# Will this change to a Trainium2 kernel pass its check?

The kernel runs 4 model parts in a row (lintf, samvit, mingru, tinystar) on the 8 cores of one Trainium2 chip. It is written with Tile and Bass and kept as a source tree under src/, which a build step joins into one file. The check builds it, runs it in the instruction-level simulator with the race detector on, and compares the outputs with a reference. The source before the change passes.

## The change

~~~diff
--- a/src/mingru/windows.py
+++ b/src/mingru/windows.py
@@ -26,5 +26,5 @@
     turned = bf16(p.bank[3])[:, 0 : 4 * N].rearrange("p (k r) -> p k r", k=4)
     piece = p.dve.after(m).tensor_copy(t("m.piece"), turned[:, :, 0 : C.SENT])
     low.free, twin.free, high.free, p.bank[3].free = y, s, c, piece
-    return piece, c
+    return piece
 
--- a/src/schedule.py
+++ b/src/schedule.py
@@ -17,7 +17,6 @@
 from src.samvit import plan as s_plan
 from src.samvit import scores as s_scores
 from src.tinystar import attend as t_attend
-from src.tinystar import keys as t_keys
 from src.tinystar import loads as t_loads
 from src.tinystar import mlp as t_mlp
 from src.tinystar import plan as t_plan
@@ -27,7 +26,7 @@
 def fill(p, core):
     m_own, m_late = m_loads.batches(p)
     vec, kn, vn, t_first, t_late = t_loads.batches(p, core)
-    for batches in (l_loads.batches(p), s_loads.batches(p, core), m_own, [vec, kn], m_late, t_first, [vn], t_late):
+    for batches in (l_loads.batches(p), s_loads.batches(p, core), m_own, m_late, [vec, kn], t_first, [vn], t_late):
         p.stream.add(batches)
 def run(tc, ins, outs):
     with ExitStack() as stack, tc.manual_schedule():
@@ -44,45 +43,43 @@
             p.stream.through("s.own", after=states.here)
             y = l_mlp.stage(p, l_mix.stage(p, k, states))
             rows = exchange.swap(p, "rows", t("l.pair")[:, 0, :], t("l.pair")[:, 1, :], y)
-            p.stream.through("s.down0", after=rows.here)
+            p.stream.through("s.up2", after=rows.here)
         with p.section("samvit"):
             s_attend.prepare(p)
             qk, v = s_attend.stage(p, side)
-            exchange.gather(p, "y0", p.gathered["y0"], t("l.pair")[:, 1, :], v)
             m_windows.prepare(p)
             mT = s_scores.stage(p, qk, v)
             heads = exchange.swap(p, "heads", t("s.other"), t("s.mT").rearrange("p j r -> p (j r)"), mT)
-            p.stream.through("m.gate", after=heads.here)
+            p.stream.through("m.wo", after=heads.here)
             s_mlp.early(p, mT)
             part = s_mlp.stage(p, heads)
             halves = exchange.scatter(p, "halves", t("s.halves"), t("s.part"), part, "R (m S j) c -> S (R m j) c", m=4, j=4)
-            p.stream.through("m.up", after=halves.here)
+            p.stream.through("m.gate", after=halves.here)
         with p.section("mingru"):
             m_scan.prepare(p)
-            piece, y1 = m_windows.stage(p, None)
+            piece = m_windows.stage(p, None)
             pieces = exchange.gather(p, "pieces", t("m.pieces"), t("m.piece").rearrange("p k r -> p (k r)"), piece)
-            p.stream.through("t.wv", after=pieces.here)
-            t_keys.turn(p, range(0, 8), (0, 1), t_keys.double(p))
-            warm.spin(p, 1, 7)
+            p.stream.through("m.up", after=pieces.here)
+            warm.spin(p, 1, 9)
             g = m_scan.stage(p, pieces)
             trail = exchange.scatter(p, "trail", t("m.gT"), t("m.g"), g)
-            exchange.gather(p, "y1", p.gathered["y1"], t("m.y1"), y1)
             p.stream.through("t.down", after=trail.here)
             m_mlp.early(p)
-            t_keys.turn(p, range(8, 12), (0, 1))
-            warm.spin(p, 1, 4)
+            warm.spin(p, 1, 6)
             m_mlp.stage(p, trail)
-        outputs.by_rank(p, p.outs[0], p.gathered["y0"])
-        outputs.by_fours(p, p.outs[1], p.gathered["y1"], 0, 16, 0)
         with p.section("tinystar"):
             t_query.prepare(p)
             q, kv = t_query.stage(p)
+            exchange.gather(p, "y0", p.gathered["y0"], t("l.pair")[:, 1, :], None)
+            exchange.gather(p, "y1", p.gathered["y1"], t("m.y1"), None)
             mT = t_attend.stage(p, q, *kv)
             h2 = t_mlp.project(p, mT)
             h2s = exchange.gather(p, "h2s", t("t.h2s"), t("t.h2T").rearrange("p k r -> p (k r)"), h2)
             exchange.gather(p, "y2", p.gathered["y2"], t("m.y2"), h2)
             shares = exchange.scatter(p, "shares", t("t.shares"), t("t.part"), t_mlp.stage(p, h2s), "R p (S c) -> S p R c")
             exchange.gather(p, "all", t("t.all"), t("t.y"), t_total.stage(p, shares))
+        outputs.by_rank(p, p.outs[0], p.gathered["y0"])
+        outputs.by_fours(p, p.outs[1], p.gathered["y1"], 0, 16, 0)
         outputs.by_fours(p, p.outs[2], p.gathered["y2"], 7, 3, 0)
         outputs.by_fours(p, p.outs[2], p.gathered["y2"], 0, 7, 3)
         nc.scalar.dma_start(out=p.outs[3], in_=t("t.all").rearrange("p s c -> p (s c)"))
--- a/src/tinystar/keys.py
+++ b/src/tinystar/keys.py
@@ -9,7 +9,8 @@
             src = t("t.kn")[:, b, 2 * i : 2 * i + 2, :].rearrange("p j e -> p (j e)")
             m = (lane if i == 2 else lane.quiet).transpose(dst[:, i * 128 : i * 128 + 128], src, t("ident"))
         out = t("t.kT")[:, b, :, :].rearrange("p i n -> p (i n)")
-        bank.free = p.dve.after(m).tensor_copy(out, dst) if n % 2 else p.act.after(m).copy(out, dst)
+        bank.free = p.act.after(m).copy(out, dst)
+    return bank.free
 def double(p):
     t = p.t
     return p.dve.tensor_copy(t("t.kn")[64:128, :, 5, :], t("t.kn")[0:64, :, 5, :])
--- a/src/tinystar/query.py
+++ b/src/tinystar/query.py
@@ -4,6 +4,7 @@
 from src.common.turn import bf16
 from src.common.vectors import JOINED, REPEATED, SIX, columns
 from src.tinystar import config as C
+from src.tinystar import keys
 B = C.SEQS
 def prepare(p):
     t, pool = p.t, p.pool
@@ -27,12 +28,15 @@
     return m, dst.rearrange("p (k r) -> p k r", k=6)
 def stage(p):
     t, cols = p.t, p.t("t.cols")
+    doubled = keys.double(p)
     x = t("m.y2")[:B, :]
     root = statistics(p, x, C.CHUNKS, t("stat"), t("mean"), t("root")[:, 0:1], C.EPS, None)
     xn = centred(p, t("t.xn")[:, 0:512], x, t("mean"), t("root")[:, 0:1], root)
+    old = keys.turn(p, range(0, 6), (4, 5), doubled)
     m, src = turned(p, t("t.xn")[:, 0:512], REPEATED, 0, xn)
     hT = affine(p, t("t.hT"), src, C.TILES_A, C.GAIN_A, C.BIAS_A, [m, p.cols_t])
     p.bank[0].free = hT
+    old = keys.turn(p, range(6, 12), (4, 5))
     q, qb = None, p.bank[1]
     for j in range(6):
         q = chain(p, qb.ap[:, j * B : j * B + B], cols_by(t("t.hT"), t("t.wq"), slice(j * 128, j * 128 + 128)), hT)
@@ -48,14 +52,15 @@
             dst, part = t("t.qq")[lo : lo + 64, :, first : first + 6], src[lo : lo + 64, :, :].rearrange("p k r -> p r k")
             marks.append(p.act.after(s, p.zeros).copy(dst, part) if src is swapped else p.dve.after(s, p.zeros).tensor_copy(dst, part))
     p.bank[0].free = marks
-    return marks, new_entries(p, hT)
-def new_entries(p, hT):
+    k, v = new_entries(p, hT, old)
+    return marks, ([old, k], v)
+def new_entries(p, hT, old):
     t, rows = p.t, p.t("t.rows")
     kb, vb = p.bank[2], p.bank[3]
     wk = t("t.wk").rearrange("p k a e -> p k (a e)")
     k = chain(p, kb.ap[:, 0:B], cols_by(t("t.hT"), wk, slice(0, 128)) + [bias_col(p, rows, C.ROW_K, slice(0, 128), B)], hT)
     v = chain(p, vb.ap[:B, 0:64], rows_by(t("t.hT"), t("t.wv"), slice(0, 64)) + [bias_row(p, rows, C.ROW_V, slice(0, 64), B)])
-    k = p.act.after(k).copy(t("t.kT")[64:128, :, 2, 64], kb.ap[64:128, 0:B])
+    k = p.act.after(k, old).copy(t("t.kT")[64:128, :, 2, 64], kb.ap[64:128, 0:B])
     v = p.act.after(v).copy(t("t.vnew"), vb.ap[:B, 0:64])
     kb.free = vb.free = v
     return k, p.stream.move(t("t.vn")[64:65, :, 5, :], t("t.vnew"), v)
~~~

## Review

The diff moves the key transposes of keys.turn into t_query.stage with banks (4, 5) and makes new_entries wait on the mark old. This look reads src/tinystar/query.py, named in the diff: which banks, tiles and marks do the statements around keys.turn use, and where does the new key land in t.kT?

~~~text
$ cat -n src/tinystar/query.py | sed -n '1,64p'
1	from src.common.isa import ALU, FN
2	from src.common.mm import bias_col, bias_row, chain, cols_by, rows_by
3	from src.common.norm import centred, statistics
4	from src.common.turn import bf16
5	from src.common.vectors import JOINED, REPEATED, SIX, columns
6	from src.tinystar import config as C
7	B = C.SEQS
8	def prepare(p):
9	    t, pool = p.t, p.pool
10	    parts = [(t("t.wide"), JOINED), (t("t.wide"), SIX), (t("t.tall"), [slice(0, 128)])]
11	    p.cols_t = columns(p, t("t.cols"), parts, 7, None, p.act)
12	    pool.tensor_copy(t("t.swap")[:, 0:64], t("ident")[:, 64:128])
13	    pool.tensor_copy(t("t.swap")[:, 64:128], t("ident")[:, 0:64])
14	    pool.tensor_copy(t("t.sel"), t("t.pick"))
15	    p.act.engine.preload_act_table(FN.Exp)
16	    p.zeros = [pool.memset(t("t.qq"), 0.0), pool.memset(t("t.pr")[:, :, 1, 320:384], 0.0)]
17	def affine(p, out, src, tiles, gain, bias, mark):
18	    four = p.t("t.cols")[:, tiles : tiles + 24].rearrange("p (k v) -> p k v", v=4)
19	    column = lambda v: four[:, :, v : v + 1].to_broadcast([128, 6, B])
20	    m = p.dve.after(mark).tensor_tensor(p.t("t.hf"), src, column(gain), ALU.mult)
21	    return p.dve.after(m).tensor_tensor(out, p.t("t.hf"), column(bias), ALU.add)
22	def turned(p, xn, tiles, bank, mark):
23	    dst = bf16(p.bank[bank])[:, 0 : 6 * B]
24	    for n, s in enumerate(tiles):
25	        lane = p.pe.after(mark, p.bank[bank].free)
26	        m = (lane if n == 5 else lane.quiet).transpose(dst[:, n * B : n * B + B], xn[:, s], p.t("ident")[:B, :B])
27	    return m, dst.rearrange("p (k r) -> p k r", k=6)
28	def stage(p):
29	    t, cols = p.t, p.t("t.cols")
30	    x = t("m.y2")[:B, :]
31	    root = statistics(p, x, C.CHUNKS, t("stat"), t("mean"), t("root")[:, 0:1], C.EPS, None)
32	    xn = centred(p, t("t.xn")[:, 0:512], x, t("mean"), t("root")[:, 0:1], root)
33	    m, src = turned(p, t("t.xn")[:, 0:512], REPEATED, 0, xn)
34	    hT = affine(p, t("t.hT"), src, C.TILES_A, C.GAIN_A, C.BIAS_A, [m, p.cols_t])
35	    p.bank[0].free = hT
36	    q, qb = None, p.bank[1]
37	    for j in range(6):
38	        q = chain(p, qb.ap[:, j * B : j * B + B], cols_by(t("t.hT"), t("t.wq"), slice(j * 128, j * 128 + 128)), hT)
39	    out = qb.ap[:, 0 : 6 * B].rearrange("p (k r) -> p k r", k=6)
40	    bias = cols[:, C.BIAS_Q : C.BIAS_Q + 6].rearrange("p (k a) -> p k a", a=1).to_broadcast([128, 6, B])
41	    q = p.dve.after(q).tensor_tensor(t("t.hf"), out, bias, ALU.add)
42	    q = p.dve.after(q).tensor_scalar(t("t.qT"), t("t.hf"), C.SCALE, None, ALU.mult)
43	    s = chain(p, p.bank[0].ap[:, 0 : 6 * B], [(t("t.swap"), t("t.qT").rearrange("p k r -> p (k r)"))], [q, p.bank[0].free])
44	    swapped = p.bank[0].ap[:, 0 : 6 * B].rearrange("p (k r) -> p k r", k=6)
45	    marks = []
46	    for lo, even, odd in ((0, t("t.qT"), swapped), (64, swapped, t("t.qT"))):
47	        for first, src in ((0, even), (6, odd)):
48	            dst, part = t("t.qq")[lo : lo + 64, :, first : first + 6], src[lo : lo + 64, :, :].rearrange("p k r -> p r k")
49	            marks.append(p.act.after(s, p.zeros).copy(dst, part) if src is swapped else p.dve.after(s, p.zeros).tensor_copy(dst, part))
50	    p.bank[0].free = marks
51	    return marks, new_entries(p, hT)
52	def new_entries(p, hT):
53	    t, rows = p.t, p.t("t.rows")
54	    kb, vb = p.bank[2], p.bank[3]
55	    wk = t("t.wk").rearrange("p k a e -> p k (a e)")
56	    k = chain(p, kb.ap[:, 0:B], cols_by(t("t.hT"), wk, slice(0, 128)) + [bias_col(p, rows, C.ROW_K, slice(0, 128), B)], hT)
57	    v = chain(p, vb.ap[:B, 0:64], rows_by(t("t.hT"), t("t.wv"), slice(0, 64)) + [bias_row(p, rows, C.ROW_V, slice(0, 64), B)])
58	    k = p.act.after(k).copy(t("t.kT")[64:128, :, 2, 64], kb.ap[64:128, 0:B])
59	    v = p.act.after(v).copy(t("t.vnew"), vb.ap[:B, 0:64])
60	    kb.free = vb.free = v
61	    return k, p.stream.move(t("t.vn")[64:65, :, 5, :], t("t.vnew"), v)
~~~

The lines show new_entries writing t.kT column 64 of tile 2 through p.act and returning a bare mark k; the change returns the list [old, k] and passes old to after. This grep follows after and quiet, used there: where are they defined?

~~~text
$ grep -rnE 'def (after|quiet|flat|turn|double|through|move|gather|swap|scatter|by_rank|by_fours|spin|early|statistics|centred|chain|add|section)\b' src
src/tinystar/residual.py:7:def early(p):
src/tinystar/keys.py:2:def turn(p, seqs, banks, ready=None):
src/tinystar/keys.py:13:def double(p):
src/samvit/mlp.py:12:def early(p, mT):
src/common/mm.py:1:def chain(p, out, steps, ready=None, part=None):
src/common/turn.py:4:def turn(p, src, banks, tiles, ready):
src/common/norm.py:2:def statistics(p, x, chunks, stat, mean, root, eps, ready):
src/common/norm.py:9:def centred(p, out, x, mean, root, mark):
src/common/warm.py:1:def spin(p, bank, count, after=None):
src/common/outputs.py:1:def by_rank(p, out, gathered):
src/common/outputs.py:3:def by_fours(p, out, gathered, first, count, at):
src/common/stream.py:14:    def add(self, batches):
src/common/stream.py:16:    def through(self, name, after=None):
src/common/stream.py:36:    def move(self, dst, src, ready):
src/common/lanes.py:17:    def after(self, *marks):
src/common/exchange.py:20:def gather(p, name, every, mine, ready):
src/common/exchange.py:22:def scatter(p, name, out, mine, ready, pattern="R p S f -> S p R f", **sizes):
src/common/exchange.py:24:def swap(p, name, theirs, mine, ready):
src/common/program.py:25:    def section(self, name):
src/mingru/mlp.py:13:def early(p):
~~~

The grep puts after at src/common/lanes.py:17, without showing how it treats lists. This look reads that file: does a mark waited on by its own engine produce a semaphore wait or nothing, does after flatten a nested list, and what does quiet leave out?

~~~text
$ cat -n src/common/lanes.py | sed -n '1,60p'
1	EPOCH = [0]
2	class Mark:
3	    def __init__(self, sem, count):
4	        self.sem, self.count, self.epoch = sem, count, EPOCH[0]
5	class Quiet:
6	    def __init__(self, lane):
7	        self.lane = lane
8	    def __getattr__(self, op):
9	        return lambda *args, **how: self.lane.issue(op, False, args, how)
10	class Lane:
11	    def __init__(self, name, engine, sem):
12	        self.name, self.engine, self.sem = name, engine, sem
13	        self.quiet = Quiet(self)
14	        self.begin()
15	    def begin(self):
16	        self.count, self.covered, self.seen, self.touched = 0, True, {}, {}
17	    def after(self, *marks):
18	        for m in marks:
19	            if isinstance(m, (list, tuple)):
20	                self.after(*m)
21	            elif m is not None and m.epoch == EPOCH[0] and self.seen.get(id(m.sem), 0) < m.count:
22	                self.engine.wait_ge(m.sem, m.count)
23	                self.seen[id(m.sem)] = m.count
24	        return self
25	    def issue(self, op, marked, args, how):
26	        for a in (*args, *how.values()):
27	            tensor = getattr(a, "tensor", None)
28	            if tensor is not None and tensor.name not in self.touched:
29	                self.touched[tensor.name] = a
30	        inst = getattr(self.engine, op)(*args, **how)
31	        self.covered = marked
32	        if not marked:
33	            return None
34	        inst.then_inc(self.sem, 1)
35	        self.count += 1
36	        return Mark(self.sem, self.count)
37	    def __getattr__(self, op):
38	        return lambda *args, **how: self.issue(op, True, args, how)
~~~

The same grep puts gather at line 20, scatter at 22 and swap at 24 of src/common/exchange.py, and the diff passes None as the ready mark of the y0 and y1 gathers. This look asks: what does a gather wait for, on which queue does it issue, and which buffers and semaphores does it use?

~~~text
$ cat -n src/common/exchange.py | sed -n '1,60p'
1	from concourse.replica_groups import get_cc_xor_peer_info
2	from src.common.isa import GROUP
3	from src.common.lanes import Mark
4	CORES_PER_NODE = 128
5	class Sent:
6	    def __init__(self, here, there):
7	        self.here, self.there = here, there
8	def _semaphores(p, name):
9	    return [p.tc.alloc_semaphore(f"{name}_{end}", fresh=True) for end in ("in", "out")]
10	def _track(p, arrived, n, dst, sent, m, src):
11	    p.foreign += [(arrived, n, dst), (sent, m, src)]
12	    return Sent(Mark(sent, m), Mark(arrived, n))
13	def _broadcast(p, name, dst, src, ready, **how):
14	    arrived, sent = _semaphores(p, name)
15	    pool = p.pool.after(ready).engine
16	    if not p.entered:
17	        how["bir_kernel_barrier"], p.entered = GROUP, True
18	    trigger = pool.remote_dma_broadcast_einops(dst, src, remote_sem=arrived, local_sem=sent, **how)
19	    return _track(p, arrived, trigger.ins.remote_sem_inc(), dst, sent, pool.remote_dma_broadcast_local_sem_inc, src)
20	def gather(p, name, every, mine, ready):
21	    return _broadcast(p, name, every, mine, ready, repeat="R p f -> S p R f")
22	def scatter(p, name, out, mine, ready, pattern="R p S f -> S p R f", **sizes):
23	    return _broadcast(p, name, out, mine, ready, rearrange=pattern, sizes=sizes or None)
24	def swap(p, name, theirs, mine, ready):
25	    arrived, sent = _semaphores(p, name)
26	    pool = p.nc.gpsimd
27	    for arm in pool.switch_core_id(n=CORES_PER_NODE):
28	        peer = get_cc_xor_peer_info(arm.logical, 4)
29	        pool.wait_ge(ready.sem, ready.count)
30	        pool.remote_dma(theirs, mine, remote_sem=arrived, local_sem=sent, pid=peer.peer_pid, routing_id=peer.peer_routing_id, dma_engine_mask=peer.peer_dma_mask)
31	    n = bin(peer.peer_dma_mask).count("1")
32	    return _track(p, arrived, n, theirs, sent, n, mine)
~~~

Lines 17 to 24 of src/common/lanes.py show nested lists flattened, a real wait on an engine's own semaphore, and marks of an older EPOCH dropped without a wait; exchange.py issues its broadcasts through p.pool, with the kernel barrier on the first one, and its swaps through p.nc.gpsimd. section was placed in src/common/program.py: what does it wait for at its end, and how are p.foreign and the banks set?

~~~text
$ cat -n src/common/program.py | sed -n '1,80p'
1	from contextlib import contextmanager
2	from src.common.arena import Arena
3	from src.common.lanes import EPOCH, Lane
4	from src.common.stream import Stream
5	class Bank:
6	    def __init__(self, ap):
7	        self.ap, self.free = ap, None
8	class Program:
9	    def __init__(self, tc, ins, outs, plan, stack):
10	        self.tc, self.nc = tc, tc.nc
11	        nc = tc.nc
12	        self.ins = {k: v[tuple(slice(None) for _ in v.shape)] for k, v in ins.items()}
13	        self.outs = [v[:, :] for v in outs]
14	        engines = dict(pe=nc.tensor, act=nc.scalar, dve=nc.vector, pool=nc.gpsimd)
15	        self.lanes = {k: Lane(k, e, tc.alloc_semaphore("lane_" + k)) for k, e in engines.items()}
16	        self.pe, self.act, self.dve, self.pool = (self.lanes[k] for k in engines)
17	        self.arena = Arena(tc, plan, stack)
18	        self.pairs = self.arena.pairs
19	        self.bank = [Bank(self.pairs[i // 2][:, i % 2, :]) for i in range(8)]
20	        self.stream = Stream(self)
21	        self.entered = False
22	    def t(self, name):
23	        return self.arena.ap(name)
24	    @contextmanager
25	    def section(self, name):
26	        done = {}
27	        EPOCH[0] += 1
28	        with self.tc.tile_critical(name=name, done=done):
29	            for lane in self.lanes.values():
30	                lane.begin()
31	            for bank in self.bank:
32	                bank.free = None
33	            self.stream.begin()
34	            self.finished, self.foreign = {}, []
35	            yield
36	            self.stream.finish(done)
37	            for sem, count, ap in self.foreign:
38	                done.setdefault((sem, count), []).append(whole(ap))
39	            for lane in self.lanes.values():
40	                assert lane.covered, f"{name}: the last instructions of {lane.name} raise nothing"
41	                if lane.count:
42	                    late = [whole(a) for n, a in lane.touched.items() if n not in self.finished]
43	                    done.setdefault((lane.sem, lane.count), []).extend(late)
44	            for tensor, mark in self.finished.values():
45	                done.setdefault((mark.sem, mark.count), []).append(tensor)
46	    def finish(self, ap, mark):
47	        self.finished[ap.tensor.name] = (whole(ap), mark)
48	def whole(ap):
49	    t = ap.tensor
50	    return t[tuple(slice(None) for _ in t.shape)]
~~~

Taken with the diff, exchange.py shows the gathers of l.pair and m.y1 issued with no mark when ready is None, so the tiles must outlive their sections. This grep follows the tile names in the diff: where are l.pair, m.y1, t.kn, t.kT, t.wq, m.wo, m.gate and s.up2 placed or used, and who else reads m.y1 or t.kT?

~~~text
$ grep -rnE '"(l\.pair|m\.y1|t\.kn|t\.kT|t\.vn|s\.up2|m\.wo|m\.gate|m\.up|t\.wv|t\.down|t\.wq)"|EPOCH' src
src/tinystar/query.py:38:        q = chain(p, qb.ap[:, j * B : j * B + B], cols_by(t("t.hT"), t("t.wq"), slice(j * 128, j * 128 + 128)), hT)
src/tinystar/query.py:57:    v = chain(p, vb.ap[:B, 0:64], rows_by(t("t.hT"), t("t.wv"), slice(0, 64)) + [bias_row(p, rows, C.ROW_V, slice(0, 64), B)])
src/tinystar/query.py:58:    k = p.act.after(k).copy(t("t.kT")[64:128, :, 2, 64], kb.ap[64:128, 0:B])
src/tinystar/query.py:61:    return k, p.stream.move(t("t.vn")[64:65, :, 5, :], t("t.vnew"), v)
src/tinystar/mlp.py:28:        steps = [(t("t.sel"), t("t.x1")[:, C.COLS[c]]), bias_row(p, t("t.eighth"), C.ROW_DOWN, C.COLS[c], C.TOTAL)] + [(t("t.hid")[:, j, :], t("t.down")[:, j, C.COLS[c]], hid[j], p.stream.mark("t.down")) for j in range(3)]
src/tinystar/plan.py:16:        ("t.kn", (128, 12, 6, 64), BF16),
src/tinystar/plan.py:17:        ("t.vn", (128, 12, 6, 64), BF16),
src/tinystar/plan.py:18:        ("t.kT", (128, 12, 3, 128), BF16),
src/tinystar/plan.py:21:        ("t.wq", (128, 6, 768), BF16),
src/tinystar/plan.py:23:        ("t.wv", (128, 6, 64), BF16),
src/tinystar/plan.py:28:        ("t.down", (128, 3, 768), BF16),
src/tinystar/loads.py:37:        Batch("t.kn", cache(p, core, "k", t("t.kn"))),
src/tinystar/loads.py:38:        Batch("t.vn", cache(p, core, "v", t("t.vn"))),
src/tinystar/loads.py:41:    first = [Batch("t.wq", split(t("t.wq"), "w_q")), Batch("t.wk", wk), Batch("t.wv", split(t("t.wv"), "w_v"))]
src/tinystar/attend.py:16:            m = (lane if last else lane.quiet).matmul(pair[out, half, 0:384], t("t.qq")[lo : lo + 64, b, :], t("t.kT")[lo : lo + 64, b, :, :].rearrange("p i n -> p (i n)"), start=True, stop=True)
src/tinystar/attend.py:43:            r = (lane if last else lane.quiet).matmul(out[rows, :], t("t.prT")[:n, g, j, rows], t("t.vn")[:n, b, j, :], start=j == 0, stop=j == 5)
src/tinystar/keys.py:9:            src = t("t.kn")[:, b, 2 * i : 2 * i + 2, :].rearrange("p j e -> p (j e)")
src/tinystar/keys.py:11:        out = t("t.kT")[:, b, :, :].rearrange("p i n -> p (i n)")
src/tinystar/keys.py:15:    return p.dve.tensor_copy(t("t.kn")[64:128, :, 5, :], t("t.kn")[0:64, :, 5, :])
src/samvit/mlp.py:47:    hid = up_gelu(p, t("s.hid"), t("s.h2T"), t("s.up"), t("s.cols"), C.BIAS_UP, (0, 1, 6, 7), h2, [p.stream.mark("s.up0", "s.up1", "s.up2")] * 3)
src/samvit/attend.py:21:    m = p.dve.tensor_copy(t("s.x"), t("l.pair")[:, bass.ds(side, 1), :])
src/schedule.py:46:            rows = exchange.swap(p, "rows", t("l.pair")[:, 0, :], t("l.pair")[:, 1, :], y)
src/schedule.py:51:            exchange.gather(p, "y0", p.gathered["y0"], t("l.pair")[:, 1, :], v)
src/schedule.py:55:            p.stream.through("m.gate", after=heads.here)
src/schedule.py:59:            p.stream.through("m.up", after=halves.here)
src/schedule.py:64:            p.stream.through("t.wv", after=pieces.here)
src/schedule.py:69:            exchange.gather(p, "y1", p.gathered["y1"], t("m.y1"), y1)
src/schedule.py:70:            p.stream.through("t.down", after=trail.here)
src/common/slots.py:5:    ("l.pair", (128, 2, 512), BF16),
src/common/lanes.py:1:EPOCH = [0]
src/common/lanes.py:4:        self.sem, self.count, self.epoch = sem, count, EPOCH[0]
src/common/lanes.py:21:            elif m is not None and m.epoch == EPOCH[0] and self.seen.get(id(m.sem), 0) < m.count:
src/common/program.py:3:from src.common.lanes import EPOCH, Lane
src/common/program.py:27:        EPOCH[0] += 1
src/mingru/windows.py:18:    y = p.dve.after(a).tensor_copy(t("m.y1")[:, 0:512], low.ap[:N, :])
src/mingru/windows.py:23:    xn = p.dve.after(y, s).scalar_tensor_tensor(t("m.xn"), t("m.y1")[:, 0:512], root, t("m.ga"), ALU.mult, ALU.mult)
src/mingru/windows.py:24:    c = p.act.after(c).copy(t("m.y1")[:, 512:768], high.ap[:N, 0:256])
src/mingru/mlp.py:15:    chain(p, residual(p), [(t("m.order"), t("m.y1")[:, 0:512]), bias_row(p, t("m.rows"), 0, ALL, C.ROWS)], p.bank[RESIDUAL].free, part="first")
src/mingru/mlp.py:18:    x1 = chain(p, residual(p), rows_by(t("m.gT"), t("m.wo"), ALL), [trail.there, p.stream.mark("m.wo")], part="next")
src/mingru/mlp.py:27:        for b, w in ((gb, t("m.gate")), (ub, t("m.up"))):
(46 lines in all)
~~~

The lines show a section's tensors, marks and foreign sends handed to tile_critical's done, and bank.free reset per section; t.kT is written in keys.py and query.py. The grep did not show where m.wo and m.y1 lie in memory. stream.py, placed at common/stream.py:14, governs loads: does mark wait for any batch, and what happens to a batch not passed to through?

~~~text
$ cat -n src/common/stream.py | sed -n '1,60p'
1	from src.common.lanes import Mark
2	RING = 24
3	class Batch:
4	    def __init__(self, name, loads, queue="sync"):
5	        self.name, self.loads, self.queue = name, loads, queue
6	class Stream:
7	    def __init__(self, program):
8	        self.nc = program.nc
9	        self.ring = [program.tc.alloc_semaphore(f"load{i}") for i in range(RING)]
10	        self.order, self.issued = [], 0
11	        self.begin()
12	    def begin(self):
13	        self.count, self.live, self.done = [0] * RING, {}, []
14	    def add(self, batches):
15	        self.order += batches
16	    def through(self, name, after=None):
17	        if after is not None:
18	            self.nc.sync.wait_ge(after.sem, after.count)
19	        while True:
20	            batch = self.order.pop(0)
21	            self.issue(batch)
22	            if batch.name == name:
23	                return
24	    def issue(self, batch):
25	        slot = self.issued % RING
26	        self.issued += 1
27	        engine = getattr(self.nc, batch.queue)
28	        if self.count[slot]:
29	            engine.wait_ge(self.ring[slot], self.count[slot])
30	        for dst, src in batch.loads:
31	            engine.dma_start(out=dst, in_=src).then_inc(self.ring[slot], 16)
32	        self.count[slot] += 16 * len(batch.loads)
33	        mark = self.live[batch.name] = Mark(self.ring[slot], self.count[slot])
34	        self.done += [(mark, dst) for dst, _ in batch.loads]
35	        return mark
36	    def move(self, dst, src, ready):
37	        self.nc.scalar.wait_ge(ready.sem, ready.count)
38	        mark = self.issue(Batch("move", [(dst, src)], "scalar"))
39	        self.done.append((mark, src))
40	        return mark
41	    def mark(self, *names):
42	        return [self.live.get(n) for n in names]
43	    def finish(self, done):
44	        for mark, ap in self.done:
45	            t = ap.tensor
46	            done.setdefault((mark.sem, mark.count), []).append(t[tuple(slice(None) for _ in t.shape)])
~~~

The diff reorders the batches in fill and moves the through limits. The Batch entries, seen at tinystar/loads.py:37 to 41, name the batches; this grep lists the Batch and mark lines in src/: which batches follow each other, and which of them do the stages wait on by stream.mark?

~~~text
$ grep -rnE 'Batch\(|stream\.mark|stream\.through|def batches|return .*(own|late|vec|first)' src
src/tinystar/mlp.py:12:        x1 = chain(p, out, rows_by(t("t.mT"), t("t.wo"), C.COLS[c]), [mT, p.stream.mark("t.wo")], part="next")
src/tinystar/mlp.py:25:    hid = up_gelu(p, t("t.hid"), x, t("t.up"), t("t.cols"), C.BIAS_UP, (0, 1, 2), h2s.there, [p.stream.mark("t.up")] * 3, per_bank=1)
src/tinystar/mlp.py:28:        steps = [(t("t.sel"), t("t.x1")[:, C.COLS[c]]), bias_row(p, t("t.eighth"), C.ROW_DOWN, C.COLS[c], C.TOTAL)] + [(t("t.hid")[:, j, :], t("t.down")[:, j, C.COLS[c]], hid[j], p.stream.mark("t.down")) for j in range(3)]
src/tinystar/loads.py:22:def batches(p, core):
src/tinystar/loads.py:25:    plain = lambda name, src: Batch("t." + name, [(t("t." + name), i(src).rearrange("(k p) n -> p k n", p=128))])
src/tinystar/loads.py:29:        Batch("t.vec", wide_loads([i(n) for n in C.WIDE], t("t.wide")) + tall_loads([i(n) for n in C.TALL], t("t.tall")) + [
src/tinystar/loads.py:37:        Batch("t.kn", cache(p, core, "k", t("t.kn"))),
src/tinystar/loads.py:38:        Batch("t.vn", cache(p, core, "v", t("t.vn"))),
src/tinystar/loads.py:41:    first = [Batch("t.wq", split(t("t.wq"), "w_q")), Batch("t.wk", wk), Batch("t.wv", split(t("t.wv"), "w_v"))]
src/tinystar/loads.py:42:    return *own, first, [plain("wo", "w_o"), Batch("t.up", [(t("t.up"), tiled(i("w_up")))]), plain("down", "w_down")]
src/samvit/mlp.py:23:        x1 = chain(p, out, [(other[:, k, :], t("s.far")[:, k, C.COLS[c]]) for k in range(3)], [heads.there, p.stream.mark("s.far")], part="next")
src/samvit/mlp.py:47:    hid = up_gelu(p, t("s.hid"), t("s.h2T"), t("s.up"), t("s.cols"), C.BIAS_UP, (0, 1, 6, 7), h2, [p.stream.mark("s.up0", "s.up1", "s.up2")] * 3)
src/samvit/mlp.py:50:        steps += [(t("s.hid")[:, j, :], t("s.down")[:, j, C.COLS[c]], hid[j], p.stream.mark(f"s.down{j // 6}")) for j in range(12)]
src/samvit/loads.py:5:def batches(p, core):
src/samvit/loads.py:7:    w = lambda name, src: Batch("s." + name, list(zip((t("s." + name)[:, 0:4, :], t("s." + name)[:, 4:6, :]), tiled(i(src), joined=True))))
src/samvit/loads.py:13:        Batch("s.vec", wide_loads([i(n) for n in C.WIDE], t("s.wide")) + tall_loads([i(n) for n in C.TALL], t("s.tall"))),
src/samvit/loads.py:14:        Batch("s.rows", wide_loads([i(n) for n in C.ROWS], t("s.rows"))),
src/samvit/loads.py:15:        Batch("s.hank", [(t("s.hank"), bass.AP(i("pos_bias").tensor, 384, [[1, 128], [1023, 6], [1, 128]]))]),
src/samvit/loads.py:19:        Batch("s.own", [(t("s.own"), pick(half))]),
src/samvit/loads.py:20:        Batch("s.far", [(t("s.far"), pick(1 - half))]),
src/samvit/loads.py:21:        *[Batch(f"s.up{c}", [(t("s.up")[:, 2 * c : 2 * c + 2, :], up[:, 2 * c : 2 * c + 2, :])]) for c in range(3)],
src/samvit/loads.py:22:        *[Batch(f"s.down{c}", [(t("s.down")[:, 6 * c : 6 * c + 6, :], down[:, 6 * c : 6 * c + 6, :])]) for c in range(2)],
src/schedule.py:40:            p.stream.through("l.up0")
src/schedule.py:44:            p.stream.through("s.own", after=states.here)
src/schedule.py:47:            p.stream.through("s.down0", after=rows.here)
src/schedule.py:55:            p.stream.through("m.gate", after=heads.here)
src/schedule.py:59:            p.stream.through("m.up", after=halves.here)
src/schedule.py:64:            p.stream.through("t.wv", after=pieces.here)
src/schedule.py:70:            p.stream.through("t.down", after=trail.here)
src/common/stream.py:38:        mark = self.issue(Batch("move", [(dst, src)], "scalar"))
src/common/vectors.py:13:    return [(stack[i : i + 1, : v.shape[0]], v.rearrange("(a n) -> a n", a=1)) for i, v in enumerate(vectors)]
src/mingru/mlp.py:18:    x1 = chain(p, residual(p), rows_by(t("m.gT"), t("m.wo"), ALL), [trail.there, p.stream.mark("m.wo")], part="next")
src/mingru/mlp.py:30:                m = chain(p, p.bank[b].ap[:, n * rows : n * rows + rows], [(w[:, k, j * 128 : j * 128 + 128], t("m.h2T")[:, k, :]) for k in range(4)], [h2, p.stream.mark("m.gate", "m.up"), p.bank[b].free])
src/mingru/mlp.py:35:    steps = [(t("m.hid")[:, j, :], t("m.down")[:, j, :], hid[j // 4], p.stream.mark("m.down")) for j in range(12)]
src/mingru/loads.py:4:def batches(p):
src/mingru/loads.py:6:    plain = lambda name, src: Batch("m." + name, [(t("m." + name), i(src).rearrange("(k p) n -> p k n", p=128))])
src/mingru/loads.py:7:    w = lambda name, src: Batch("m." + name, [(t("m." + name), tiled(i(src)))])
src/mingru/loads.py:9:    small = Batch("m.vec", tall_loads([i("b_u"), i("b_f")], t("m.vec")) + [
src/mingru/loads.py:15:    return own, [w("gate", "w_mgate"), w("up", "w_mup"), plain("down", "w_mdown")]
src/mingru/scan.py:15:    mf, mu, my = chain(p, f, over(t("m.wf")), [pieces.there, p.stream.mark("m.wf", "m.wu", "m.wy"), [p.bank[b].free for b in (4, 5, 6)]]), chain(p, u, over(t("m.wu"))), chain(p, y, over(t("m.wy")))
(57 lines in all)
~~~

The batch lines and stream.py show through issuing in list order, so m.gate, m.up, m.down, t.vec and t.kn now load later than before. Open: do l.pair, m.y1, t.kn keep their bytes until the later reads; does attend wait for banks 4 and 5? The earlier grep placed l.pair at src/common/slots.py:5: how are tiles and their lifetimes assigned there?

~~~text
$ cat -n src/common/slots.py | sed -n '1,70p'
1	from src.common.arena import pack
2	from src.common.isa import BF16
3	PLAN = pack("recv", 0, ("l_attend", "t_sum"), [
4	    ("l.states", (128, 8, 260), BF16),
5	    ("l.pair", (128, 2, 512), BF16),
6	    ("s.other", (128, 384), BF16),
7	    ("s.halves", (128, 768), BF16),
8	    ("m.pieces", (128, 8, 192), BF16),
9	    ("m.gT", (128, 8, 40), BF16),
10	    ("t.h2s", (128, 8, 72), BF16),
11	    ("t.shares", (96, 8, 96), BF16),
12	    ("t.all", (96, 8, 96), BF16),
13	])
14	OUTPUTS = {"y0": (128, 8, 512), "y1": (64, 8, 768), "y2": (40, 8, 512)}
15	def gathered(p):
16	    return {n: p.nc.dram_tensor("gathered_" + n, list(s), BF16)[:, :, :] for n, s in OUTPUTS.items()}
~~~

slots.py lines 3 to 13 put l.pair in a pack spanning l_attend to t_sum beside the other received tiles, so the late y0 read keeps its bytes if pack means what its phases suggest. The grep named src/tinystar/plan.py for t.kn, t.kT: what offsets and phases do these t tiles get, and do they name m.y1 or m.y2?

~~~text
$ cat -n src/tinystar/plan.py | sed -n '1,76p'
1	from src.common.arena import pack
2	from src.common.isa import BF16, F32
3	FIRST, A, M, S = "l_attend", "t_attend", "t_mlp", "t_sum"
4	PLAN = [
5	    *pack("const", 12192, (FIRST, S), [
6	        ("t.wide", (4, 768), BF16),
7	        ("t.tall", (9, 128), BF16),
8	        ("t.cols", (128, 58), F32),
9	        ("t.rows", (4, 768), BF16),
10	        ("t.eighth", (2, 768), BF16),
11	        ("t.pick", (12, 96), F32),
12	        ("t.sel", (12, 96), BF16),
13	        ("t.swap", (128, 128), BF16),
14	    ]),
15	    *pack("w4", 0, (FIRST, A), [
16	        ("t.kn", (128, 12, 6, 64), BF16),
17	        ("t.vn", (128, 12, 6, 64), BF16),
18	        ("t.kT", (128, 12, 3, 128), BF16),
19	    ]),
20	    *pack("w1", 36864, ("s_attend", A), [
21	        ("t.wq", (128, 6, 768), BF16),
22	        ("t.wk", (128, 6, 2, 64), BF16),
23	        ("t.wv", (128, 6, 64), BF16),
24	    ]),
25	    *pack("w2", 20480, ("m_scan", S), [
26	        ("t.wo", (128, 6, 768), BF16),
27	        ("t.up", (128, 6, 384), BF16),
28	        ("t.down", (128, 3, 768), BF16),
29	    ]),
30	    *pack("act", 2048, (A, S), [
31	        ("t.xn", (12, 768), BF16),
32	        ("t.hT", (128, 6, 12), BF16),
33	        ("t.hf", (128, 6, 12), F32),
34	        ("t.qT", (128, 6, 12), BF16),
35	        ("t.qq", (128, 12, 32), BF16),
36	        ("t.vnew", (12, 64), BF16),
37	        ("t.top", (128, 3), F32),
38	        ("t.tot", (128, 3, 2), F32),
39	        ("t.inv", (128, 3), F32),
40	        ("t.mix", (128, 3, 64), BF16),
41	        ("t.mT", (128, 6, 12), BF16),
42	        ("t.h2T", (128, 6, 12), BF16),
43	        ("t.x1", (12, 768), BF16),
44	        ("t.hid", (128, 3, 96), BF16),
45	    ]),
46	    *pack("w2", 0, (A, S), [
47	        ("t.pr", (128, 3, 2, 384), BF16),
48	        ("t.prT", (128, 3, 6, 128), BF16),
49	    ]),
50	    *pack("w2", 9216, (M, S), [
51	        ("t.part", (96, 768), BF16),
52	        ("t.y", (96, 96), BF16),
53	        ("t.sum", (96, 96), F32),
54	    ]),
55	]
~~~

plan.py puts t.kn, t.vn, t.kT in w4 from l_attend to t_attend, so the late transposes keep their bytes, and the act pack of tinystar starts at 2048 from t_attend; it names no m tile. The y1 gather now reads m.y1 in that section: does the mingru plan keep m.y1 below 2048 and through the tinystar phases?

~~~text
$ grep -rnE 'pack\(|^ +\("m\.|^[A-Z, ]+ = ' src/mingru
src/mingru/windows.py:6:N = C.OWN
src/mingru/config.py:1:EPS = 1e-6
src/mingru/config.py:2:SHIFT = 1.5
src/mingru/config.py:3:WIDTH = 512
src/mingru/config.py:4:OWN, SENT = 64, 48
src/mingru/config.py:5:CRIT, REST = 12, 28
src/mingru/config.py:6:ROWS = CRIT + REST
src/mingru/config.py:7:LENGTH = 320
src/mingru/mlp.py:8:ALL = slice(0, 512)
src/mingru/mlp.py:9:RESIDUAL = 7
src/mingru/mlp.py:10:RING = ((1, 2), (3, 4), (5, 6))
src/mingru/plan.py:3:FIRST, A, G, M, T = "l_attend", "m_scan", "m_gates", "m_mlp", "t_attend"
src/mingru/plan.py:4:PLAN = [
src/mingru/plan.py:5:    *pack("const", 8608, (FIRST, M), [
src/mingru/plan.py:6:        ("m.vec", (2, 128), BF16),
src/mingru/plan.py:7:        ("m.cols", (128, 3), F32),
src/mingru/plan.py:8:        ("m.rows", (1, 512), BF16),
src/mingru/plan.py:9:        ("m.ga", (64, 512), BF16),
src/mingru/plan.py:10:        ("m.gm", (40, 512), BF16),
src/mingru/plan.py:11:        ("m.fold", (128, 64), BF16),
src/mingru/plan.py:12:        ("m.order", (64, 40), BF16),
src/mingru/plan.py:14:    *pack("w3", 0, (FIRST, M), [
src/mingru/plan.py:15:        ("m.wy", (128, 4, 128), BF16),
src/mingru/plan.py:16:        ("m.wu", (128, 4, 128), BF16),
src/mingru/plan.py:17:        ("m.wf", (128, 4, 128), BF16),
src/mingru/plan.py:18:        ("m.wo", (128, 8, 512), BF16),
src/mingru/plan.py:20:    *pack("w1", 0, ("s_attend", M), [
src/mingru/plan.py:21:        ("m.gate", (128, 4, 1536), BF16),
src/mingru/plan.py:22:        ("m.up", (128, 4, 1536), BF16),
src/mingru/plan.py:23:        ("m.down", (128, 12, 512), BF16),
src/mingru/plan.py:25:    *pack("act", 0, (A, T), [("m.y1", (64, 768), BF16)]),
src/mingru/plan.py:26:    *pack("act", 2048, (A, M), [
src/mingru/plan.py:27:        ("m.total", (64, 2), F32),
src/mingru/plan.py:28:        ("m.junk", (64, 512), BF16),
src/mingru/plan.py:29:        ("m.xn", (64, 512), BF16),
src/mingru/plan.py:30:        ("m.piece", (128, 4, 48), BF16),
src/mingru/plan.py:32:    *pack("act", 5120, (A, M), [
src/mingru/plan.py:33:        ("m.th", (128, 320), F32),
src/mingru/plan.py:34:        ("m.keep", (128, 320), F32),
src/mingru/plan.py:35:        ("m.feed", (128, 320), F32),
(49 lines in all)
~~~

mingru/plan.py:25 holds m.y1 at act 0 from m_scan to t_attend, under tinystar's act 2048, so that read is clear of the listed t tiles. Still open: do keys.turn and the score matmuls, seen at attend.py:16, wait for the frees of banks 4 and 5 and for the marks in kv?

~~~text
$ grep -rnE 'pair|lane|bank = |def stage|def turn|early|\.free|scores\(|\bk, v\b' src/tinystar
src/tinystar/query.py:22:def turned(p, xn, tiles, bank, mark):
src/tinystar/query.py:25:        lane = p.pe.after(mark, p.bank[bank].free)
src/tinystar/query.py:26:        m = (lane if n == 5 else lane.quiet).transpose(dst[:, n * B : n * B + B], xn[:, s], p.t("ident")[:B, :B])
src/tinystar/query.py:28:def stage(p):
src/tinystar/query.py:35:    p.bank[0].free = hT
src/tinystar/query.py:43:    s = chain(p, p.bank[0].ap[:, 0 : 6 * B], [(t("t.swap"), t("t.qT").rearrange("p k r -> p (k r)"))], [q, p.bank[0].free])
src/tinystar/query.py:50:    p.bank[0].free = marks
src/tinystar/query.py:60:    kb.free = vb.free = v
src/tinystar/total.py:2:def stage(p, shares):
src/tinystar/mlp.py:13:    row = p.pairs[PAIR][:B, :, :].rearrange("p a f -> p (a f)")[:, 0:768]
src/tinystar/mlp.py:20:    p.bank[4].free = p.bank[5].free = p.act.after(xn).copy(t("t.x1"), row)
src/tinystar/mlp.py:22:def stage(p, h2s):
src/tinystar/mlp.py:29:        m = chain(p, out, steps, p.bank[4 + c].free)
src/tinystar/loads.py:40:    wk = [pair for a in range(2) for pair in split(t("t.wk")[:, :, a, :], "w_k")]
src/tinystar/attend.py:5:from src.tinystar.residual import early
src/tinystar/attend.py:8:def scores(p, g, q, k):
src/tinystar/attend.py:9:    t, pair = p.t, p.pairs[1 + g]
src/tinystar/attend.py:14:            lane = p.pe.after(q, k, p.bank[2 + 2 * g].free, p.bank[3 + 2 * g].free)
src/tinystar/attend.py:16:            m = (lane if last else lane.quiet).matmul(pair[out, half, 0:384], t("t.qq")[lo : lo + 64, b, :], t("t.kT")[lo : lo + 64, b, :, :].rearrange("p i n -> p (i n)"), start=True, stop=True)
src/tinystar/attend.py:19:    return p.dve.after(m).tensor_reduce(p.t("t.top")[:, g : g + 1], p.pairs[1 + g][:, :, 0:384], XY, ALU.max, negate=True)
src/tinystar/attend.py:21:    t, pair = p.t, p.pairs[1 + g]
src/tinystar/attend.py:23:        m = p.act.after(top, p.zeros).activation(t("t.pr")[:, g, half, 0:n], pair[:, half, 0:n], FN.Exp, bias=t("t.top")[:, g : g + 1], accum_out=t("t.tot")[:, g, half : half + 1])
src/tinystar/attend.py:24:    p.bank[2 + 2 * g].free = p.bank[3 + 2 * g].free = m
src/tinystar/attend.py:27:    t, bank = p.t, p.bank[g % 2]
src/tinystar/attend.py:30:        lane = p.pe.after(m, bank.free)
src/tinystar/attend.py:32:        k = (lane if j == 5 else lane.quiet).transpose(dst[:, j, :], t("t.pr")[:, g, j % 2, a : a + 128], t("ident"))
src/tinystar/attend.py:33:    bank.free = p.dve.after(k).tensor_copy(t("t.prT")[:, g, :, :], dst)
src/tinystar/attend.py:34:    return bank.free
src/tinystar/attend.py:41:            lane = p.pe.after(m, v if j == 5 else None, p.bank[MIX].free)
src/tinystar/attend.py:43:            r = (lane if last else lane.quiet).matmul(out[rows, :], t("t.prT")[:n, g, j, rows], t("t.vn")[:n, b, j, :], start=j == 0, stop=j == 5)
src/tinystar/attend.py:46:    t, bank = p.t, p.bank[0]
src/tinystar/attend.py:49:    p.bank[MIX].free = d
src/tinystar/attend.py:52:        lane = p.pe.after(d, bank.free)
src/tinystar/attend.py:53:        k = (lane if g == 2 else lane.quiet).transpose(dst[:, 128 * g : 128 * g + 128], t("t.mix")[:, g, :], t("ident"))
src/tinystar/attend.py:57:    bank.free = d
src/tinystar/attend.py:59:def stage(p, q, k, v):
src/tinystar/attend.py:61:    raw = [scores(p, g, q, k) for g in groups]
src/tinystar/attend.py:70:            early(p)
src/tinystar/residual.py:6:    return [p.pairs[PAIR][:rows, 0, :], p.pairs[PAIR][:rows, 1, 0:256]]
src/tinystar/residual.py:7:def early(p):
(46 lines in all)
~~~

The last lines show scores waiting on q, k and the frees of banks 2+2g and 3+2g, so banks 4 and 5 and the kv marks are waited on. The output stopped at 40 lines before keys.py, so the bank wait of keys.turn itself stayed unread.

## Verdict

1. The change moves the key transposes into tinystar on banks 4 and 5 with ACT copies, sends y0 and y1 there without a mark, and loads many batches later.
2. t.kT: before, the section end ordered the turns before the new key. Now new_entries waits on old, the last ACT copy. Lane.after flattens [old, k] and really waits on its own semaphore (lanes.py:17-24); one ACT count covers the earlier copies.
3. Banks: scores for g=1 uses banks 4 and 5 and waits on their free and on q and k (attend.py:14). The wait inside keys.turn is unread and weighed as open, though its bank reuse is likely as in the old calls.
4. Memory: t.kn and t.kT lie in w4 through t_attend (tinystar/plan.py:15-19). l.pair lies in recv through t_sum (slots.py:3-5). m.y1 lies at act 0 through t_attend, 1536 bytes from 768 columns of two bytes, under the act pack at 2048 (mingru/plan.py:25).
5. Missing marks: marks of older sections are dropped anyway (lanes.py:21); section ends hand over touched tensors and sends (program.py:36-45). That the tinystar entry waits on them is likely, not read.
6. Loads: batches move later, ahead of their stream.mark users; the sync waits follow sends already issued. The order inside m_own is unread.
7. The greatest risk, new key against old copies, is closed by step 2.

Forecast: passes.

## The check

~~~text
tile_stack_lintf_samvit_mingru_tinystar.py: 45 modules, 1434 lines
Relative error of output 0 in the simulator: 2.730e-03
Relative error of output 1 in the simulator: 4.127e-03
Relative error of output 2 in the simulator: 5.113e-03
Relative error of output 3 in the simulator: 6.109e-03
1 passed
~~~

## What the pass rests on

The check passed, with relative errors from 2.730e-03 to 6.109e-03, as forecast. The bank wait of keys.turn was left unread. src/tinystar/keys.py is named in the diff: does each transpose wait on bank.free, and which marks guard the last copies into t.kT?

~~~text
$ cat -n src/tinystar/keys.py | sed -n '1,20p'
1	from src.common.turn import bf16
2	def turn(p, seqs, banks, ready=None):
3	    t = p.t
4	    for n, b in enumerate(seqs):
5	        bank = p.bank[banks[n % len(banks)]]
6	        dst = bf16(bank)[:, 0:384]
7	        for i in range(3):
8	            lane = p.pe.after(ready, bank.free)
9	            src = t("t.kn")[:, b, 2 * i : 2 * i + 2, :].rearrange("p j e -> p (j e)")
10	            m = (lane if i == 2 else lane.quiet).transpose(dst[:, i * 128 : i * 128 + 128], src, t("ident"))
11	        out = t("t.kT")[:, b, :, :].rearrange("p i n -> p (i n)")
12	        bank.free = p.act.after(m).copy(out, dst)
13	    return bank.free
14	def double(p):
15	    t = p.t
16	    return p.dve.tensor_copy(t("t.kn")[64:128, :, 5, :], t("t.kn")[0:64, :, 5, :])
~~~

Each transpose passes bank.free to after, and old is the mark of the last ACT copy, which closes the bank question. The new-key copy in query.py waits on old from the same engine. This grep asks which docs describe how the race detector orders two accesses by one engine.

~~~text
$ grep -rnE '[Rr]ace.?[Dd]etect|same engine|same-engine|RaceCondition|in program order|write-after-write|WAW' docs
(library or docs, not printed)
~~~

That grep showed no rule for two ACT writes in a row. This grep asks whether the Scalar page says that two ACT instructions in a row need a wait.

~~~text
$ grep -rnE 'race|overlap|in order|back-to-back|semaphore|finish' docs/trainium-docs/engines/03-scalar-engine.md
(library or docs, not printed)
~~~

The grep of the Scalar page hit line 134 alone, which gives timing and no rule on order, so that question is unanswered. This grep asks the library stubs and sources: does the race detector report two unwaited writes by one engine, or count them as ordered?

~~~text
$ grep -rnE 'RaceCondition|race_detect\w*|same.engine.*(write|order|race)|WriteAfterWrite|\bWAW\b' lib/concourse
(library or docs, not printed)
~~~

The grep pointed to lib/concourse/race_detector.pyi, exceptions at lines 41 to 54 and a rule near line 141, without answering for one engine's writes. This look reads that stub: does it describe how two instructions of one engine with no wait between them are judged?

~~~text
$ cat -n lib/concourse/race_detector.pyi | sed -n '76,155p'
(library or docs, not printed)
~~~

Lines 76 to 155 of the stub did not show how unwaited writes of one engine are judged, so that stays open. The change put old into the after call of the new-key copy in query.py, while keys.py writes whole t.kT rows, column 64 of tile 2 among them, by ACT. Does the check fail when only that wait is taken away?

The wait on old in new_entries makes the ACT copy of the new key into t.kT partitions 64 to 127, tile 2, column 64 start after the last ACT copy of keys.turn has finished. That copy writes the same column for the last sequence. The mark k of the matmul chain shows the transposes done, and through their bank waits the earlier ACT copies, but not the last copy on each of the two banks. Without old, two ACT writes to the same bytes have no semaphore between them, so the race detector should report a RaceCondition if it does not count consecutive ACT writes as ordered.

~~~diff
--- a/src/tinystar/query.py
+++ b/src/tinystar/query.py
@@ -60,7 +60,7 @@
     wk = t("t.wk").rearrange("p k a e -> p k (a e)")
     k = chain(p, kb.ap[:, 0:B], cols_by(t("t.hT"), wk, slice(0, 128)) + [bias_col(p, rows, C.ROW_K, slice(0, 128), B)], hT)
     v = chain(p, vb.ap[:B, 0:64], rows_by(t("t.hT"), t("t.wv"), slice(0, 64)) + [bias_row(p, rows, C.ROW_V, slice(0, 64), B)])
-    k = p.act.after(k, old).copy(t("t.kT")[64:128, :, 2, 64], kb.ap[64:128, 0:B])
+    k = p.act.after(k).copy(t("t.kT")[64:128, :, 2, 64], kb.ap[64:128, 0:B])
     v = p.act.after(v).copy(t("t.vnew"), vb.ap[:B, 0:64])
     kb.free = vb.free = v
     return k, p.stream.move(t("t.vn")[64:65, :, 5, :], t("t.vnew"), v)
~~~

Likely a data race: RaceCondition on t.kT between the last ACT copies of keys.turn and the ACT copy of the new key. The rule for one engine's consecutive writes was not read, so a pass remains possible.

~~~text
tile_stack_lintf_samvit_mingru_tinystar.py: 45 modules, 1434 lines
E   concourse.bass_interp.WorkerRaceCondition: Worker process crashed during simulation: 1 (exit code 1), 2 (exit code 1), 3 (exit code 1), 4 (exit code 1), 5 (exit code 1), 6 (exit code 1), 7 (exit code 1), 8 (exit code 1)
E   Worker 1 raised bass_rust.RaceCondition: Single-core race (core 0)
E   WRITE(timed_kernel/t.kT_2129) without proper synchronization with prior op WRITE(timed_kernel/t.kT_2129) which is Activation instruction #91, but this WRITE is only synchronized with Activation instructions through #90.
E   Prior Instruction I-2204 : ACT TensorCopy wait:S[lane_pe]>=108 out=[dt.bfloat16@timed_kernel/t.kT_2129_set+3840:[[4608, 128], [1, 384]]] in=[dt.bfloat16@pair2_set:[[2048, 128], [1, 384]]]  update:S[lane_act]++1 layer=timed_kernel
E   Current Instruction I-2278 : ACT TensorCopy wait:S[lane_pe]>=117 out=[dt.bfloat16@timed_kernel/t.kT_2129_set+295232:[[4608, 64], [384, 12]]] in=[dt.float32@pair1_set+65536:[[1024, 64], [1, 12]]]  update:S[lane_act]++1 layer=timed_kernel
E   Prior WRITE AP: PhysicalAccessPattern(ap=[[4608, 128], [1, 384]], offset=3840, dtype=dt.bfloat16, dynamic_ap_info=None, memref='timed_kernel/t.kT_2129', memsetref='timed_kernel/t.kT_2129_set', shape_register=None, bass_ap=None)
E   Current WRITE AP: PhysicalAccessPattern(ap=[[4608, 64], [384, 12]], offset=295232, dtype=dt.bfloat16, dynamic_ap_info=None, memref='timed_kernel/t.kT_2129', memsetref='timed_kernel/t.kT_2129_set', shape_register=None, bass_ap=None)
E   Shadow view of prior WRITE:1124
E   Shadow view of current WRITE:1193
E   Prior Instruction Traceback:
E     File "test_sim_stack_lintf_samvit_mingru_tinystar.py", line 1161, in test_tile_stack_lintf_samvit_mingru_tinystar
E       _rtest()
E     File "test_sim_stack_lintf_samvit_mingru_tinystar.py", line 867, in test_tile_stack_lintf_samvit_mingru_tinystar
E       _ret = tile_stack_lintf_samvit_mingru_tinystar_kernel(tc, ins, outs)
E     File "src/main.py:16, in tile_stack_lintf_samvit_mingru_tinystar_kernel
E       schedule__run(tc, ins, outs)
E     File "src/schedule.py:72, in schedule__run
E       q, kv = tinystar_query__stage(p)
E     File "src/tinystar/query.py:39, in tinystar_query__stage
E       old = tinystar_keys__turn(p, range(6, 12), (4, 5))
E     File "src/tinystar/keys.py:12, in tinystar_keys__turn
E       bank.free = p.act.after(m).copy(out, dst)
E     File "src/common/lanes.py:38, in <lambda>
E       return lambda *args, **how: self.issue(op, True, args, how)
E     File "src/common/lanes.py:30, in issue
E       inst = getattr(self.engine, op)(*args, **how)
E   Current Instruction Traceback:
E     File "test_sim_stack_lintf_samvit_mingru_tinystar.py", line 1161, in test_tile_stack_lintf_samvit_mingru_tinystar
E       _rtest()
E     File "test_sim_stack_lintf_samvit_mingru_tinystar.py", line 867, in test_tile_stack_lintf_samvit_mingru_tinystar
E       _ret = tile_stack_lintf_samvit_mingru_tinystar_kernel(tc, ins, outs)
E     File "src/main.py:16, in tile_stack_lintf_samvit_mingru_tinystar_kernel
E       schedule__run(tc, ins, outs)
E     File "src/schedule.py:72, in schedule__run
E       q, kv = tinystar_query__stage(p)
E     File "src/tinystar/query.py:55, in tinystar_query__stage
E       k, v = tinystar_query__new_entries(p, hT, old)
E     File "src/tinystar/query.py:63, in tinystar_query__new_entries
E       k = p.act.after(k).copy(t("t.kT")[64:128, :, 2, 64], kb.ap[64:128, 0:tinystar_query__B])
E     File "src/common/lanes.py:38, in <lambda>
...
E     File "src/common/lanes.py:30, in issue
E       inst = getattr(self.engine, op)(*args, **how)
E   caused by RuntimeError: in instruction I-2278: OpDebugInfo(OpDebugInfoData { op_name: None, tensorizer_id: None, filename: Some("tile_stack_lintf_samvit_mingru_tinystar.py"), lineno: Some(94), bass_funcname: Some("common_lanes__Lane.issue"), kernel_name: Some("test_tile_stack_lintf_samvit_mingru_tinystar:timed_kernel"), 
E   (The other workers' errors are in this exception's `raised`, and on stderr.)
1 failed
~~~

## Why

keys.turn now runs inside t_query.stage, so its ACT copies into t.kT share a section with the ACT copy of the new key into tile 2, column 64 of every sequence. In query.py, new_entries waits on old, the lane_act mark of the last of those copies, and the check passed. With only that wait removed, all 8 workers crashed; worker 1 raised RaceCondition between two ACT writes to t.kT, the earlier at offset 3840 (sequence 10), Activation #91, the later synchronized only through #90. The runs do not isolate the bank waits, the later loads or the unmarked y0 and y1 gathers. The new key's copy failed when the t.kT copies of keys.turn shared its section without a wait on the last; it held with that wait, and before the change with keys.turn in an earlier section.

Read before the verdict: src/tinystar/query.py:1-64, src/common/lanes.py:1-60, src/common/exchange.py:1-60, src/common/program.py:1-80, src/common/stream.py:1-60, src/common/slots.py:1-70, src/tinystar/plan.py:1-76.
